# Will this change to a Trainium2 kernel pass its check?

The kernel runs 3 model parts in a row (qformer, siglip, santa) on the 8 cores of one Trainium2 chip. It is written with Tile and Bass and kept as a source tree under src/, which a build step joins into one file. The check builds it, runs it in the instruction-level simulator with the race detector on, and compares the outputs with a reference. The source before the change passes.

## The change

~~~diff
--- a/src/santa/load.py
+++ b/src/santa/load.py
@@ -1,9 +1,9 @@
 from concourse import bass
 def blocks(k, name):
     return k.ins["santa_" + name].rearrange("(j p) c -> p j c", p=128)
-def cache(k, name, t, st):
+def cache(k, name, t, st, seqs=slice(0, 12)):
     src = k.ins["santa_" + name][:, 0, :, :].rearrange("b (p i) e -> p b (i e)", i=4)
-    st.load(t, (t[:].rearrange("p b i e -> p b (i e)"), src))
+    st.load(t, (t[:].rearrange("p b i e -> p b (i e)")[:, seqs, :], src[:, seqs, :]))
 def new_weights(k, p, st):
     st.load(p.kv_raw, *[(p.kv_raw[:, :, 128 * n : 128 * n + 128], blocks(k, name)) for n, name in enumerate(("w_k", "w_v"))])
 def half(k, st, name, pair, i, queue=None):
--- a/src/schedule.py
+++ b/src/schedule.py
@@ -71,12 +71,12 @@
         qformer.self_half(k, p)
         st.after("o_0")
         qformer_load.cross(k, p, st)
+        extra = [*siglip_load.vectors(k, k.stack4), *santa_load.vectors(k, t, k.stack4)]
+        more_vectors(k, "vectors4", k.nc.sync, k.stack4, extra)
         qformer.first_out(k, p)
         qformer.cross_queries(k, p)
         st.after("v")
         qformer_load.late(k, p, st)
-        extra = [*siglip_load.vectors(k, k.stack4), *santa_load.vectors(k, t, k.stack4)]
-        more_vectors(k, "vectors4", k.nc.sync, k.stack4, extra)
         qformer_load.up_weights(k, p, st)
         qformer.cross_half(k, p)
         st.after("mix1")
@@ -110,17 +110,18 @@
         siglip.late_send(k, s)
         siglip.early_ffn(k, s)
         st.after("s_ye_0")
-        santa_load.cache(k, "v_past", t.v_nat, st)
+        santa_load.cache(k, "v_past", t.v_nat, st, slice(0, 6))
         siglip.late_up(k, s)
         last(k, s, t)
         st.after("t_h_0")
-        santa_load.half(k, st, "w_o", t.w_o, 0)
+        santa_load.cache(k, "v_past", t.v_nat, st, slice(6, 12))
         santa.new_weights(k, t)
         siglip.late_down(k, s)
         santa.queries_half(k, t)
         s.y[LATE].send(k, 0)
         st.after("t_q")
-        santa_load.half(k, st, "w_o", t.w_o, 1)
+        for i in range(2):
+            santa_load.half(k, st, "w_o", t.w_o, i)
         for _ in k.x.on_first(SP):
             store(k, k.outs[0], k.y0_all)
         santa.turn_keys(k, t)
~~~

## Review

The diff moves the vectors4 load ahead of qformer.first_out, splits the v_past load into two sequence slices, and moves the first w_o half behind t_q, where the second already stood, in src/schedule.py. What order of loads, compute steps and st.after calls surrounds the first of these hunks?

~~~text
$ cat -n src/schedule.py | sed -n '1,80p'
1	from src.common.arena import BF, Arena
2	from src.common.attend import Scratch
3	from src.common.consts import Consts
4	from src.common.exchange import SP, Exchanges
5	from src.common.lines import Section
6	from src.common.norm import Norm
7	from src.common.rows_out import natural, send, store
8	from src.common.setup import more_vectors, setup
9	from src.common.stream import Stream
10	from src.common.warm import Warm
11	from src.common.vectors import Columns, Stack
12	from src.qformer import layer as qformer
13	from src.qformer import load as qformer_load
14	from src.qformer.plan import Plan as QformerPlan
15	from src.santa import layer as santa
16	from src.santa import load as santa_load
17	from src.santa import residual as santa_residual
18	from src.santa.plan import Plan as SantaPlan
19	from src.siglip import layer as siglip
20	from src.siglip import load as siglip_load
21	from src.siglip import residual as siglip_residual
22	from src.siglip.config import EARLY, LATE
23	from src.siglip.pack import gains, pack
24	from src.siglip.plan import Plan as SiglipPlan
25	GATED = ("o_0", "v", "mix1", "x1_0", "y_1", "s_x0_0", "s_mix", "s_x1e_0", "s_ye_0", "t_h_0", "t_q")
26	class Memory:
27	    def __init__(self, a):
28	        self.kept = a.region("kept", 25 * 1024)
29	        self.early = a.region("early", 44544)
30	        self.outs = a.region("outs", 24576)
31	        self.siglip = a.region("siglip", 29120)
32	        self.siglip_out = a.region("siglip_out", 20736)
33	        self.work = a.region("work", 62 * 1024)
34	        self.last = self.work.again(36 * 1024)
35	class State:
36	    def __init__(self, tc, ins, outs):
37	        self.tc, self.nc, self.ins, self.outs = tc, tc.nc, ins, outs
38	        self.arena = Arena(self.nc)
39	        self.memory = m = Memory(self.arena)
40	        put = m.kept.put
41	        self.sems = {n: tc.alloc_semaphore("line_" + n) for n in ("pe", "act", "dve", "pool")}
42	        self.consts, self.norm, self.attn = Consts(self, put), Norm(put), Scratch(put)
43	        self.stack, self.stack2, self.stack3, self.stack4 = (Stack(put, f"stack{i}", n) for i, n in enumerate((3, 20, 48, 104)))
44	        columns = Columns(self.stack, self.stack2, self.stack3, self.stack4)
45	        self.col, self.wide, self.cols, self.col16 = columns.col, columns.wide, columns.cols, columns.col16
46	        self.stream, self.warm = Stream(self), Warm(put, BF)
47	        self.y0_all = self.nc.dram_tensor("y0_all", [256, 768], BF)
48	        self.y1_all = self.nc.dram_tensor("y1_all", [256, 1152], BF)
49	def between(k, p, s):
50	    with Section(k, "q_end") as sec:
51	        a = qformer.close(k, sec, p)
52	        siglip_residual.enter(k, sec, s, p.y0T, a)
53	    s.x0.send(k)
54	def last(k, s, t):
55	    with Section(k, "s_end") as sec:
56	        santa_residual.enter(k, sec, t, s.y1T, siglip.close(k, sec, s, EARLY, 0))
57	    t.h.send(k)
58	def run(tc, ins, outs):
59	    k = State(tc, ins, outs)
60	    m, st = k.memory, k.stream
61	    p, s, t = QformerPlan(m), SiglipPlan(m), SantaPlan(m)
62	    with tc.manual_schedule():
63	        halves = [*p.x, p.o, p.y, *s.halves(), t.h]
64	        names = ["k", "v", "mix1", "y0", "s_mix", "y1", "t_res", "t_q", "t_mix", "t_y", *[n for h in halves for n in h.names()]]
65	        shared = [*p.shared(), *s.shared(), *t.shared(), k.y0_all, k.y1_all]
66	        k.x = Exchanges(k, names, shared, GATED, m.kept.put)
67	        setup(k, p, lambda k, s_: (santa.tables(k, s_, t), siglip.weights_tail(k, s_, s)))
68	        qformer_load.first(k, p, st)
69	        qformer_load.later_vectors(k, k.stack3)
70	        more_vectors(k, "vectors3", k.nc.sync, k.stack3)
71	        qformer.self_half(k, p)
72	        st.after("o_0")
73	        qformer_load.cross(k, p, st)
74	        qformer.first_out(k, p)
75	        qformer.cross_queries(k, p)
76	        st.after("v")
77	        qformer_load.late(k, p, st)
78	        extra = [*siglip_load.vectors(k, k.stack4), *santa_load.vectors(k, t, k.stack4)]
79	        more_vectors(k, "vectors4", k.nc.sync, k.stack4, extra)
80	        qformer_load.up_weights(k, p, st)
~~~

Lines 72 to 79, the source before the change, show vectors4 behind st.after("v"), with the vectors of siglip and santa; the diff puts it behind st.after("o_0") and the loads of cross. The later hunks remain to be seen: what does src/schedule.py issue from line 80 on, around the v_past and w_o loads and the steps that use them?

~~~text
$ cat -n src/schedule.py | sed -n '80,150p'
80	        qformer_load.up_weights(k, p, st)
81	        qformer.cross_half(k, p)
82	        st.after("mix1")
83	        qformer_load.down_weights(k, p, st)
84	        santa_load.half(k, st, "w_q", t.w_q, 0)
85	        qformer.second_out(k, p)
86	        st.after("x1_0")
87	        siglip_load.loads(k, s, st)
88	        qformer.ffn(k, p)
89	        pack(k, s)
90	        st.after("y_1")
91	        siglip_load.out_weights(k, s, st, slice(0, 4))
92	        santa_load.half(k, st, "w_q", t.w_q, 1)
93	        st.meet(*p.shared())
94	        between(k, p, s)
95	        st.after("s_x0_0")
96	        siglip_load.out_weights(k, s, st, slice(4, 8))
97	        siglip_load.up_weights(k, s, st)
98	        siglip_load.out_rest(k, s, st)
99	        gains(k, s)
100	        siglip.attention(k, s)
101	        natural(k, "y0_rows", p.y0T, p.y0, 6, (6,))
102	        send(k, "y0", k.y0_all, p.y0)
103	        santa.query_weights(k, t, [h[:, 4, :] for h in s.hid])
104	        st.after("s_mix")
105	        siglip_load.down_weights(k, s, st)
106	        siglip.out(k, s)
107	        st.after("s_x1e_0")
108	        santa_load.cache(k, "k_past", t.k_nat, st)
109	        santa_load.new_weights(k, t, st)
110	        siglip.late_send(k, s)
111	        siglip.early_ffn(k, s)
112	        st.after("s_ye_0")
113	        santa_load.cache(k, "v_past", t.v_nat, st)
114	        siglip.late_up(k, s)
115	        last(k, s, t)
116	        st.after("t_h_0")
117	        santa_load.half(k, st, "w_o", t.w_o, 0)
118	        santa.new_weights(k, t)
119	        siglip.late_down(k, s)
120	        santa.queries_half(k, t)
121	        s.y[LATE].send(k, 0)
122	        st.after("t_q")
123	        santa_load.half(k, st, "w_o", t.w_o, 1)
124	        for _ in k.x.on_first(SP):
125	            store(k, k.outs[0], k.y0_all)
126	        santa.turn_keys(k, t)
127	        santa.send_residual(k, t)
128	        santa.attention_half(k, t)
129	        siglip.late_close(k, s)
130	        natural(k, "y1_rows", s.y1T, s.y1, 9, (6, 5))
131	        send(k, "y1", k.y1_all, s.y1)
132	        st.meet(*s.shared(), t.res_got, *t.h.all, t.q_got, t.kv_got, k.y0_all, *t.w_o, t.k_nat, t.v_nat, t.kv_raw)
133	        st.meet(*t.w_q, s.w_up, s.w_down, *s.w_o, *s.w_raw)
134	        santa.out_half(k, t)
135	        for _ in k.x.on_first(SP):
136	            store(k, k.outs[1], k.y1_all)
137	            santa.store(k, t, outs[2])
138	        k.x.close()
~~~

Line 113 loads t.v_nat once, before t_h_0, and line 132 meets t.v_nat and t.w_o; the change gives t.v_nat two loads and moves t.w_o after t_q. Line 9 imports Stream from src.common.stream. How do its load, after and meet key semaphores?

~~~text
$ cat -n src/common/stream.py | sed -n '1,60p'
1	SLOTS = 12
2	RUN = 768
3	def chunks(n, run=RUN):
4	    parts = -(-n // run)
5	    cuts = [n * i // parts for i in range(parts + 1)]
6	    return [slice(a, b) for a, b in zip(cuts, cuts[1:])]
7	class Stream:
8	    def __init__(self, k):
9	        self.k, self.turn, self.gate = k, 0, None
10	        self.ring = [k.tc.alloc_semaphore(f"ring{i}") for i in range(SLOTS)]
11	    def take(self):
12	        self.turn += 1
13	        return self.ring[(self.turn - 1) % SLOTS]
14	    def load(self, tensor, *parts, reads=(), run=RUN, queue=None):
15	        sem, queue = self.take(), queue or self.k.nc.sync
16	        gate, self.gate = self.gate, None
17	        tensors = [t[:] for t in (tensor, gate, *reads) if t is not None]
18	        pieces = [(v[..., c], x[..., c]) for v, x in parts for c in chunks(v.shape[-1], run)]
19	        with self.k.tc.tile_critical(name=f"load{self.turn}", done={(sem, 16 * len(pieces)): tensors}):
20	            if gate is not None:
21	                queue.keepalive_nop([queue.lower_ap(gate[:])])
22	            for view, source in pieces:
23	                queue.dma_start(out=view, in_=source).then_inc(sem, 16)
24	    def meet(self, *tensors):
25	        self.k.nc.sync.keepalive_nop([self.k.nc.sync.lower_ap(t[:]) for t in tensors])
26	    def after(self, event):
27	        self.gate = self.k.x.gates[event] if isinstance(event, str) else event
~~~

Stream.load takes ring semaphores 12 apart, puts the gate on the first load after st.after, and lists only tensor, gate and reads in done. Hazards so far: ring reuse, t.v_nat written twice, memory under t.w_o and vectors4. How does more_vectors, imported from src/common/setup.py at line 8 of the schedule, stage vectors4?

~~~text
$ cat -n src/common/setup.py | sed -n '1,60p'
1	from src.common.lines import Section
2	from src.qformer import heads
3	from src.qformer import load as qformer_load
4	def setup(k, p, tables):
5	    nc, c, act, sp, take = k.nc, k.consts, k.nc.scalar, k.nc.sync, k.stream.take
6	    half = c.masks(nc)
7	    with Section(k, "tokens") as s:
8	        for t, (view, source) in zip(p.x_nat, qformer_load.tokens(k, p)):
9	            sem = take()
10	            act.dma_start(out=view, in_=source).then_inc(sem, 16)
11	            s.counted(sem, 16, t)
12	        ones = s.dve.did(nc.vector.memset(c.ones[:], 1.0))
13	        s.hand(c.ones, ones)
14	        s.hand(k.warm.source, s.dve.did(nc.vector.memset(k.warm.source[:], 1.0)))
15	        s.dve.did(nc.vector.memset(c.twos[:], 2.0))
16	        k.pid_dve = nc.vector.partition_id()
17	        c.identity(k, s, ones)
18	    with Section(k, "setup") as s:
19	        k.pid = sp.partition_id()
20	        for i, (t, view, source) in enumerate(qformer_load.own_weights(k, p)):
21	            sem = take()
22	            sp.dma_start(out=view, in_=source).then_inc(sem, 16)
23	            s.counted(sem, 16, t)
24	            if i == 1:
25	                sem = take()
26	                for view, source in qformer_load.own_vectors(k, p, k.stack, half):
27	                    sp.dma_start(out=view, in_=source).then_inc(sem, 16)
28	                s.counted(sem, 16 * len(k.stack.parts), k.stack.raw)
29	        act.preload_act_table_set("natural_log_exp_and_others")
30	        c.fill(k, s)
31	        heads.zeros(k, s, p)
32	        for stack in (k.stack3, k.stack4):
33	            s.pool.settle()
34	            s.pool.did(nc.gpsimd.memset(stack.raw[:], 0.0))
35	        tables(k, s)
36	    qformer_load.norm_vectors(k, k.stack2)
37	    more_vectors(k, "vectors2", act, k.stack2)
38	def more_vectors(k, name, queue, stack, extra=()):
39	    parts, sem = [*stack.parts, *[x for _, *xs in extra for x in xs]], k.stream.take()
40	    with Section(k, name) as s:
41	        for view, source in parts:
42	            queue.dma_start(out=view, in_=source).then_inc(sem, 16)
43	        s.counted(sem, 16 * len(parts), stack.raw, *[t for t, *_ in extra])
~~~

Lines 38 to 43 show vectors4 writes stack.raw and every tile named by extra, so moving it before qformer.first_out is safe only if those tiles lie over nothing still live. Which tiles do siglip and santa vectors name, and where do the plans place them and t.v_nat, t.w_o?

~~~text
$ grep -rnE 'def vectors|v_nat|t\.w_o|self\.w_o|stack4|\.region\(|\.again\(|at\(|extra|vec|w_raw =|after=' src
src/main.py:4:    cols, rows, vec = (None, ALL), (ALL, None), (ALL,)
src/main.py:5:    spec = {"qformer_w_up": cols, "qformer_b_up": vec, "qformer_w_down": rows}
src/main.py:9:        spec |= {"siglip_w_" + n: cols, "siglip_b_" + n: vec}
src/main.py:12:    spec |= {"santa_w_k": rows, "santa_w_v": rows, "santa_k_past": past, "santa_v_past": past, "santa_w_o": cols, "santa_b_o": vec, "santa_w_q": cols, "santa_b_q": vec}
src/schedule.py:8:from src.common.setup import more_vectors, setup
src/schedule.py:11:from src.common.vectors import Columns, Stack
src/schedule.py:28:        self.kept = a.region("kept", 25 * 1024)
src/schedule.py:29:        self.early = a.region("early", 44544)
src/schedule.py:30:        self.outs = a.region("outs", 24576)
src/schedule.py:31:        self.siglip = a.region("siglip", 29120)
src/schedule.py:32:        self.siglip_out = a.region("siglip_out", 20736)
src/schedule.py:33:        self.work = a.region("work", 62 * 1024)
src/schedule.py:34:        self.last = self.work.again(36 * 1024)
src/schedule.py:43:        self.stack, self.stack2, self.stack3, self.stack4 = (Stack(put, f"stack{i}", n) for i, n in enumerate((3, 20, 48, 104)))
src/schedule.py:44:        columns = Columns(self.stack, self.stack2, self.stack3, self.stack4)
src/schedule.py:69:        qformer_load.later_vectors(k, k.stack3)
src/schedule.py:70:        more_vectors(k, "vectors3", k.nc.sync, k.stack3)
src/schedule.py:78:        extra = [*siglip_load.vectors(k, k.stack4), *santa_load.vectors(k, t, k.stack4)]
src/schedule.py:79:        more_vectors(k, "vectors4", k.nc.sync, k.stack4, extra)
src/schedule.py:113:        santa_load.cache(k, "v_past", t.v_nat, st)
src/schedule.py:117:        santa_load.half(k, st, "w_o", t.w_o, 0)
src/schedule.py:123:        santa_load.half(k, st, "w_o", t.w_o, 1)
src/schedule.py:132:        st.meet(*s.shared(), t.res_got, *t.h.all, t.q_got, t.kv_got, k.y0_all, *t.w_o, t.k_nat, t.v_nat, t.kv_raw)
src/common/norm.py:13:    s.dve.did(k.nc.vector.tensor_reduce(sums, w, mybir.AxisListType.X, ALU.add))
src/common/norm.py:15:    s.dve.did(k.nc.vector.tensor_scalar(sums, sums, -1.0 / n, None, ALU.mult))
src/common/norm.py:17:    return s.dve.did(k.nc.vector.tensor_scalar(w, w, sums, None, ALU.add))
src/common/norm.py:27:        a = dve.did(k.nc.vector.tensor_copy(high, flat(xb)))
src/common/norm.py:33:        a = dve.did(k.nc.vector.scalar_tensor_tensor(xb, over, -1.0 / (128 * self.n), xb, ALU.mult, ALU.add))
src/common/norm.py:36:        dve.wait(dve.did(k.nc.vector.tensor_copy(high, flat(xb))))
src/common/norm.py:37:        return dve.did(k.nc.vector.tensor_tensor(low, flat(xb), high, ALU.subtract))
src/common/norm.py:50:    scaled = dve.did(nc.vector.tensor_tensor(out, ps, gain, ALU.mult))
src/common/norm.py:69:        ins = k.nc.vector.tensor_tensor(out, ps, xb, ALU.add)
src/common/norm.py:95:    centered = dve.did(nc.vector.scalar_tensor_tensor(cen, over(mean, own), -1.0 / (128 * n), x, ALU.mult, ALU.add))
src/common/norm.py:104:    a = dve.did(nc.vector.tensor_tensor(sq, cen, cen, ALU.mult))
src/common/arena.py:14:    def at(self, name, shape, dtype, offset):
src/common/arena.py:20:        t = self.nc.alloc_sbuf_tensor_at(name, list(shape), dtype, offset=self.base + offset)
src/common/arena.py:35:        t, self.top = self.arena.at(name, shape, dtype, self.top)
src/common/lines.py:24:        engines = {"pe": nc.tensor, "act": nc.scalar, "dve": nc.vector, "pool": nc.gpsimd}
src/common/setup.py:12:        ones = s.dve.did(nc.vector.memset(c.ones[:], 1.0))
src/common/setup.py:14:        s.hand(k.warm.source, s.dve.did(nc.vector.memset(k.warm.source[:], 1.0)))
(114 lines in all)
~~~

The listing put m.last over the work region (line 34 of the schedule) but was cut before santa and siglip, so the tiles of extra and the places of t.v_nat and t.w_o are still unseen. Where does src/santa/plan.py, imported at line 18 of the schedule, place t.v_nat, t.w_o and its vector tiles?

~~~text
$ cat -n src/santa/plan.py | sed -n '1,60p'
1	from src.common.arena import BF, F32
2	from src.common.carry import Carried
3	from src.common.halves import Gathered
4	CUTS = (0, 9)
5	class Plan:
6	    def __init__(self, m):
7	        p = m.early.again().put
8	        self.kv_raw, self.w_kv = p("t_kv_raw", [128, 2, 256], BF), p("t_w_kv", [128, 2, 256], BF)
9	        self.w_q, self.w_o = ([p(f"t_{n}{i}", [128, 8, 256], BF) for i in range(2)] for n in ("w_q", "w_o"))
10	        p = m.kept.put
11	        self.row = p("t_row", [1, 256], BF)
12	        self.pick, self.mask = p("t_pick", [128, 12], BF), p("t_mask", [12, 192], BF)
13	        self.h_own = p("t_h_own", [128, 2, 96], BF)
14	        p = m.outs.again().put
15	        self.k_nat, self.v_nat = p("t_k_nat", [80, 12, 4, 128], BF), p("t_v_nat", [80, 12, 4, 128], BF)
16	        p = m.last.put
17	        self.kT = p("t_kT", [128, 12 * 321 + 48], BF)
18	        self.res_give, self.res_got = p("t_res_give", [128, 16 * 12], BF), p("t_res_got", [128, 8, 24], BF)
19	        self.h = Gathered(p, "t_h", CUTS, 12)
20	        self.b_q, self.b_kv = Carried(p, "c_t_q", 2), p("c_t_kv", [128, 2], F32)
21	        self.q_give, self.q_got = p("t_q_give", [128, 8, 24], BF), p("t_q_got", [128, 24, 24], BF)
22	        self.kv_give, self.kv_got = p("t_kv_give", [128, 8, 24], BF), p("t_kv_got", [128, 8, 24], BF)
23	        self.v_new = p("t_v_new", [128, 12], BF)
24	        self.v_rows, self.p_new = p("t_v_rows", [12, 128], BF), p("t_p_new", [12, 192], BF)
25	        self.pT = p("t_pT", [81, 4, 192], BF)
26	        self.rows = p("t_rows", [128, 2, 322], BF)
27	        self.mix_give, self.mix_all = p("t_mix_give", [128, 192], BF), p("t_mix_all", [128, 11, 192], BF)
28	        self.y, self.y_all = p("t_y", [96, 256], BF), p("t_y_all", [96, 8, 256], BF)
29	    def shared(self):
30	        return [self.res_got, *self.h.all, self.q_got, self.kv_got, self.mix_all, self.y_all]
~~~

Lines 16 to 20 put b_q and b_kv in m.last after kT, res_give, res_got and h; line 15 puts v_nat in the outs region. The work region holds other layers, too. Which tiles does src/qformer/plan.py, imported at line 14 of the schedule, put in work, early and outs, with what shapes?

~~~text
$ cat -n src/qformer/plan.py | sed -n '1,60p'
1	from src.common.arena import BF, F32
2	from src.common.attend import Rings
3	from src.common.carry import Carried
4	from src.common.halves import Gathered, Scattered
5	from src.common.norm import Residual
6	SELF = Rings(rows=(0, 1), shifted=(2, 3), sums=(5,), outputs=(4,))
7	CROSS = Rings(rows=(0, 1), shifted=(2, 3), sums=(5,), outputs=(4, 6))
8	TURN = (7, 0, 1, 2)
9	KEYS, VALUES = (6, 5), (4, 1)
10	CUTS = (0, 6)
11	class Plan:
12	    def __init__(self, m):
13	        p = m.early.put
14	        self.w_q, self.w_k, self.w_v, self.w_cq = (p(n, [128, 6, 128], BF) for n in ("w_q", "w_k", "w_v", "w_cq"))
15	        self.x_nat = [p("x_nat0", [96, 768], BF), p("x_nat1", [80, 768], BF), p("x_nat2", [80, 768], BF)]
16	        self.x_own = p("x_own", [32, 768], BF)
17	        self.mem_nat = [p("mem_nat0", [128, 4, 768], BF), p("mem_nat1", [128, 4, 640], BF)]
18	        self.w_ck, self.w_cv = (p(n, [128, 11, 192], BF) for n in ("w_ck", "w_cv"))
19	        self.memT = p("memT", [128, 11, 512], BF)
20	        p = m.outs.put
21	        self.w_o, self.w_co = p("w_o", [128, 1, 768], BF), p("w_co", [128, 8, 768], BF)
22	        p = m.kept.put
23	        self.y0T = p("y0T", [128, 6, 32], BF)
24	        self.y0 = p("y0", [32, 768], BF)
25	        p = m.work.put
26	        self.w_up = p("w_up", [128, 6, 384], BF)
27	        self.w_down = p("w_down", [128, 3, 768], BF)
28	        self.xT = p("xT", [128, 6, 256], BF)
29	        self.row_v = p("q_row_v", [1, 128], BF)
30	        self.masked_bias = p("masked_bias", [128, 2], F32)
31	        self.b_cq, self.b_up, self.b_co = Carried(p, "c_b_cq", 1), Carried(p, "c_b_up", 3), Carried(p, "c_b_co", 6)
32	        self.qz = p("qz", [128, 3, 128], BF)
33	        self.kT = p("kT", [128, 2, 512], BF)
34	        self.v = p("v", [128, 2, 4 * 128], BF)
35	        self.kT_self = p("kT_self", [128, 256], BF)
36	        self.v_self = p("v_self", [128, 2, 128], BF)
37	        self.k_give, self.v_give = ([p(f"{n}_give{h}", [128, 512], BF) for h in range(2)] for n in "kv")
38	        self.mix_give = p("mix_give", [128, 8, 32], BF)
39	        self.mix_got = p("mix_got", [128, 8, 32], BF)
40	        self.o = Scattered(p, "o", CUTS)
41	        self.xb = p("xb", [128, 6, 32], F32)
42	        self.res = Residual(p, "xb_terms", 6, 32)
43	        self.sums = p("q_sums", [128, 4], F32)
44	        self.r = p("r", [128, 6, 32], F32)
45	        x0 = Gathered(p, "x0", CUTS, 32)
46	        self.x = [x0, Gathered(p, "x1", CUTS, 32, x0.give)]
47	        self.hid = p("hid", [128, 3, 256], BF)
48	        self.y = Scattered(p, "y", (0, 4, 6))
49	    def shared(self):
50	        return [self.kT, self.v, self.mix_got, *self.o.got, *self.x[0].all, *self.x[1].all, *self.y.got]
~~~

Those lines put w_o and w_co in outs, where t_v_nat lies later, and k_give, o, x0 and more in work, the region that m.last belongs to. Hazards: both v_past slices name t_v_nat whole; the extra tiles may cover live qformer tiles; ring turns shift. Which tiles carry the extra vectors, and which lines use v_nat?

~~~text
$ grep -rnE 'Carried|\bb_kv\b|\.v_nat|^def vectors|return \[\(|return \[\*|put, self\.top|def again|def put|def settle|def counted|m\.(work|siglip_out|siglip|outs|early|kept|last)\b' src
src/schedule.py:40:        put = m.kept.put
src/schedule.py:66:        k.x = Exchanges(k, names, shared, GATED, m.kept.put)
src/schedule.py:113:        santa_load.cache(k, "v_past", t.v_nat, st)
src/schedule.py:132:        st.meet(*s.shared(), t.res_got, *t.h.all, t.q_got, t.kv_got, k.y0_all, *t.w_o, t.k_nat, t.v_nat, t.kv_raw)
src/common/arena.py:34:    def put(self, name, shape, dtype):
src/common/arena.py:38:    def again(self, offset=0):
src/common/lines.py:17:    def settle(self):
src/common/lines.py:32:    def counted(self, sem, total, *tensors):
src/common/attend.py:11:        return [*self.rows, *self.shifted, *self.sums, *self.outputs]
src/common/carry.py:5:class Carried:
src/qformer/plan.py:3:from src.common.carry import Carried
src/qformer/plan.py:13:        p = m.early.put
src/qformer/plan.py:20:        p = m.outs.put
src/qformer/plan.py:22:        p = m.kept.put
src/qformer/plan.py:25:        p = m.work.put
src/qformer/plan.py:31:        self.b_cq, self.b_up, self.b_co = Carried(p, "c_b_cq", 1), Carried(p, "c_b_up", 3), Carried(p, "c_b_co", 6)
src/qformer/load.py:7:    return [(t[:], k.ins["qformer_x"][lo:hi, :]) for t, (lo, hi) in zip(p.x_nat, ((0, 96), (96, 176), (176, 256)))]
src/qformer/load.py:31:    return [*parts, (p.row_v, p.row_v[:], k.ins["qformer_b_v"][own].unsqueeze(0))]
src/santa/projections.py:17:    s.hand(bank, s.dve.did(nc.vector.tensor_copy(p.b_kv[:], ps[:, 0:2])))
src/santa/projections.py:42:        b = s.dve.did(nc.vector.tensor_scalar(p.kv_give[:, :, 12 * n : 12 * n + 12], views[2 + n], p.b_kv[:, n : n + 1], None, ALU.add))
src/santa/plan.py:2:from src.common.carry import Carried
src/santa/plan.py:7:        p = m.early.again().put
src/santa/plan.py:10:        p = m.kept.put
src/santa/plan.py:14:        p = m.outs.again().put
src/santa/plan.py:15:        self.k_nat, self.v_nat = p("t_k_nat", [80, 12, 4, 128], BF), p("t_v_nat", [80, 12, 4, 128], BF)
src/santa/plan.py:16:        p = m.last.put
src/santa/plan.py:20:        self.b_q, self.b_kv = Carried(p, "c_t_q", 2), p("c_t_kv", [128, 2], F32)
src/santa/attention.py:68:            chain(nc, o[:, here], [(p.v_nat[:, seq, i, :], p.pT[0:80, i, here]) for i in range(4)], start=seq == 0, stop=False)
src/santa/load.py:11:def vectors(k, p, stack):
src/santa/load.py:19:    return [(p.row, (p.row[:], i["santa_b_o"][:].unsqueeze(0)))]
src/siglip/plan.py:3:from src.common.carry import Carried
src/siglip/plan.py:10:        p = m.siglip.put
src/siglip/plan.py:14:        p = m.early.again(24576).put
src/siglip/plan.py:16:        p = m.siglip_out.put
src/siglip/plan.py:18:        p = m.kept.put
src/siglip/plan.py:21:        p = m.work.again().put
src/siglip/plan.py:25:        self.b_pack, self.b_up = Carried(p, "c_s_pack", 4), Carried(p, "c_s_up", 5)
src/siglip/plan.py:36:        return [*self.x0.all, *self.x1[0].all, *self.x1[1].all, self.mix_got, *self.y[0].got, *self.y[1].got]
src/siglip/load.py:22:def vectors(k, stack):
~~~

The listing shows src/santa/load.py line 19 returning t.row, src/santa/attention.py line 68 reading v_nat, and b_kv written at src/santa/projections.py line 17; src/siglip/load.py line 22 starts the other vectors. Which tiles do those siglip vectors fill, and in which regions does src/siglip/plan.py place them?

~~~text
$ grep -rnE '(\bp|put)\("|m\.[a-z_]+\.(put|again)|^def vectors|return \[\(|return \[\*|stack\.|unsqueeze\(0\)|p\(f"' src/siglip
src/siglip/plan.py:10:        p = m.siglip.put
src/siglip/plan.py:11:        self.w_qkv = p("s_w_qkv", [128, 9, 4, 108], BF)
src/siglip/plan.py:12:        self.w_up = p("s_w_up", [128, 9, FF + REST], BF)
src/siglip/plan.py:13:        self.w_down = p("s_w_down", [128, 5, 1152], BF)
src/siglip/plan.py:14:        p = m.early.again(24576).put
src/siglip/plan.py:15:        self.w_raw = [p(f"s_raw_{n}", [128, 9, 144], BF) for n in ("q", "v", "k")]
src/siglip/plan.py:16:        p = m.siglip_out.put
src/siglip/plan.py:17:        self.w_o = [p("s_w_o0", [128, 4, 1152], BF), p("s_w_o1", [128, 5, 1152], BF)]
src/siglip/plan.py:18:        p = m.kept.put
src/siglip/plan.py:19:        self.y1T = p("s_y1T", [128, 9, 32], BF)
src/siglip/plan.py:20:        self.y1 = p("s_y1", [32, 1152], BF)
src/siglip/plan.py:21:        p = m.work.again().put
src/siglip/plan.py:24:        self.mix_got = p("s_mix_got", [128, 9, 32], BF)
src/siglip/plan.py:26:        self.qk = p("s_qk", [108, 4, 256], BF)
src/siglip/plan.py:27:        self.v = p("s_v", [128, 2, 144], BF)
src/siglip/plan.py:28:        self.mix_give, self.ext_give = p("s_mix_give", [128, 8, 32], BF), p("s_ext_give", [16, 8, 32], BF)
src/siglip/plan.py:29:        self.r = p("s_r", [128, 9, 32], F32)
src/siglip/plan.py:30:        self.xb = p("s_xb", [128, 9, 32], F32)
src/siglip/plan.py:31:        self.hid = [p(f"s_hid_{g}", [128, 5, 8 * w], BF) for g, w in zip("el", WIDTH)]
src/siglip/plan.py:36:        return [*self.x0.all, *self.x1[0].all, *self.x1[1].all, self.mix_got, *self.y[0].got, *self.y[1].got]
src/siglip/load.py:22:def vectors(k, stack):
src/siglip/load.py:25:        stack.add("s_" + n, i["siglip_" + n][:], 9)
src/siglip/load.py:26:    stack.add("s_pack", i["siglip_b_q"][:], 2, 72, spread=(0, 2))
src/siglip/load.py:27:    stack.add("s_pack", i["siglip_b_k"][:], 2, 72, spread=(1, 2))
src/siglip/load.py:28:    stack.add("s_pack", i["siglip_b_v"][:], 4, 36, start=72, spread=(0, 1))
src/siglip/load.py:29:    stack.add("s_b_up", i["siglip_b_up"][0:FF], 4)
src/siglip/load.py:30:    stack.add("s_b_up_rest", i["siglip_b_up"][FF:], 1, REST)
~~~

The lines shown give siglip vectors as stack.add rows without showing what, if anything, is returned; s_raw lies in early at 24576. Open: vectors4 takes its ring semaphore before late and runs behind o_0 rather than v. Which loads, and how many turns, does src/qformer/load.py, named in the schedule, take before vectors4?

~~~text
$ cat -n src/qformer/load.py | sed -n '1,75p'
1	from concourse import bass
2	def own_columns(pid):
3	    return bass.ds(pid // 2 * 192 + pid % 2 * 64, 128)
4	def blocks(k, name):
5	    return k.ins["qformer_" + name].rearrange("(j p) c -> p j c", p=128)
6	def tokens(k, p):
7	    return [(t[:], k.ins["qformer_x"][lo:hi, :]) for t, (lo, hi) in zip(p.x_nat, ((0, 96), (96, 176), (176, 256)))]
8	def own_vectors(k, p, stack, half):
9	    own = own_columns(k.pid)
10	    for name in ("b_k", "b_q"):
11	        stack.add("q_" + name, k.ins["qformer_" + name][own], 1)
12	    stack.add("mask", half[k.pid, :], 1)
13	    return stack.parts
14	def norm_vectors(k, stack):
15	    for n in ("b_o", "g_a", "b_a"):
16	        stack.add("q_" + n, k.ins["qformer_" + n][:], 6)
17	    for h in range(2):
18	        stack.add(f"q_b_ck{h}", k.ins["qformer_b_ck"][64 * h : 64 * h + 128], 1)
19	    return stack.parts
20	def later_vectors(k, stack):
21	    stack.add("q_b_cq", k.ins["qformer_b_cq"][own_columns(k.pid)], 1)
22	    for n in ("b_co", "g_c", "b_c", "b_down", "g_m", "b_m"):
23	        stack.add("q_" + n, k.ins["qformer_" + n][:], 6)
24	    stack.add("q_b_up", k.ins["qformer_b_up"][:], 3)
25	    rows, src = stack.reserve("q_b_cv", 8), k.ins["qformer_b_cv"].rearrange("(i c) -> i c", c=192)
26	    stack.parts += [(rows[0::2, :], src[:, 0:128]), (rows[1::2, 64:128], src[:, 128:192])]
27	    return stack.parts
28	def own_weights(k, p):
29	    own = own_columns(k.pid)
30	    parts = [(t, t[:], blocks(k, n)[:, :, own]) for n, t in (("w_k", p.w_k), ("w_q", p.w_q), ("w_v", p.w_v))]
31	    return [*parts, (p.row_v, p.row_v[:], k.ins["qformer_b_v"][own].unsqueeze(0))]
32	def first(k, p, st):
33	    x = k.ins["qformer_x"]
34	    st.load(p.w_o, (p.w_o[:, 0, :], k.ins["qformer_w_o"][own_columns(k.pid), :]))
35	    src = k.ins["qformer_mem"].rearrange("(p t) f -> p t f", t=4)
36	    for t, cols in zip(p.mem_nat, (slice(0, 768), slice(768, 1408))):
37	        st.load(t, (t[:], src[:, :, cols]))
38	    st.load(p.w_ck, (p.w_ck[:], blocks(k, "w_ck")))
39	    st.load(p.x_own, (p.x_own[0:12, :], x[bass.ds(k.pid * 12, 12), :]), (p.x_own[12:32, :], x[bass.ds(k.pid * 20 + 96, 20), :]))
40	def cross(k, p, st):
41	    st.load(p.w_cv, (p.w_cv[:], blocks(k, "w_cv")))
42	    st.load(p.w_cq, (p.w_cq[:], blocks(k, "w_cq")[:, :, own_columns(k.pid)]))
43	def out_weights(k, name, t, st):
44	    src = k.ins["qformer_" + name].rearrange("(j r) c -> r j c", r=192)
45	    st.load(t, *[(t[:, e::2, :], src[64 * e : 64 * e + 128, :, :]) for e in range(2)])
46	def late(k, p, st):
47	    out_weights(k, "w_co", p.w_co, st)
48	def up_weights(k, p, st):
49	    st.load(p.w_up, (p.w_up[:], blocks(k, "w_up")))
50	def down_weights(k, p, st):
51	    st.load(p.w_down, (p.w_down[:], blocks(k, "w_down")))
~~~

Lines 5 to 51, with setup.py lines 8 to 37, put vectors4 at turn 18 instead of 19, where it shares its semaphore with turn 6 (own vectors) and turn 30. Open: which load holds turn 30, and who waits for stack4, and where? This pattern lists st.load calls and uses of the stack's raw tile.

~~~text
$ grep -rnE 'st\.load\(|stack4|def (gains|pack|loads|out_rest|out_weights|up_weights|down_weights|turn)|stack\.raw|\.raw\b|in .*w_raw|^ +for .*: *$.*st' src
src/schedule.py:43:        self.stack, self.stack2, self.stack3, self.stack4 = (Stack(put, f"stack{i}", n) for i, n in enumerate((3, 20, 48, 104)))
src/schedule.py:44:        columns = Columns(self.stack, self.stack2, self.stack3, self.stack4)
src/schedule.py:78:        extra = [*siglip_load.vectors(k, k.stack4), *santa_load.vectors(k, t, k.stack4)]
src/schedule.py:79:        more_vectors(k, "vectors4", k.nc.sync, k.stack4, extra)
src/common/turn.py:2:def turn_blocks(k, views, bank, rows):
src/common/turn.py:9:def turn_back(k, views, bank, cols):
src/common/setup.py:28:                s.counted(sem, 16 * len(k.stack.parts), k.stack.raw)
src/common/setup.py:32:        for stack in (k.stack3, k.stack4):
src/common/setup.py:34:            s.pool.did(nc.gpsimd.memset(stack.raw[:], 0.0))
src/common/setup.py:43:        s.counted(sem, 16 * len(parts), stack.raw, *[t for t, *_ in extra])
src/common/vectors.py:5:        self.raw = put(name + "_raw", [rows, 128], dtype)
src/common/vectors.py:15:        out = self.raw[r0 : r0 + step * (rows - 1) + 1 : step, start : start + width]
src/common/vectors.py:21:        return self.raw[self.used - n : self.used, :]
src/common/vectors.py:22:    def turn(self, k, s, bank):
src/common/vectors.py:24:        a = s.pe.did(k.nc.tensor.transpose(ps, self.raw[:], k.consts.ident[0 : self.rows, 0 : self.rows]))
src/qformer/layer.py:61:        k.stack4.turn(k, s, 5)
src/qformer/inputs.py:5:def turn_x(k, s, p):
src/qformer/inputs.py:17:def turn_own(k, s, p, bank, vectors):
src/qformer/memory.py:7:def turn(k, s, p, groups):
src/qformer/load.py:34:    st.load(p.w_o, (p.w_o[:, 0, :], k.ins["qformer_w_o"][own_columns(k.pid), :]))
src/qformer/load.py:37:        st.load(t, (t[:], src[:, :, cols]))
src/qformer/load.py:38:    st.load(p.w_ck, (p.w_ck[:], blocks(k, "w_ck")))
src/qformer/load.py:39:    st.load(p.x_own, (p.x_own[0:12, :], x[bass.ds(k.pid * 12, 12), :]), (p.x_own[12:32, :], x[bass.ds(k.pid * 20 + 96, 20), :]))
src/qformer/load.py:41:    st.load(p.w_cv, (p.w_cv[:], blocks(k, "w_cv")))
src/qformer/load.py:42:    st.load(p.w_cq, (p.w_cq[:], blocks(k, "w_cq")[:, :, own_columns(k.pid)]))
src/qformer/load.py:43:def out_weights(k, name, t, st):
src/qformer/load.py:45:    st.load(t, *[(t[:, e::2, :], src[64 * e : 64 * e + 128, :, :]) for e in range(2)])
src/qformer/load.py:48:def up_weights(k, p, st):
src/qformer/load.py:49:    st.load(p.w_up, (p.w_up[:], blocks(k, "w_up")))
src/qformer/load.py:50:def down_weights(k, p, st):
src/qformer/load.py:51:    st.load(p.w_down, (p.w_down[:], blocks(k, "w_down")))
src/santa/layer.py:26:def turn_keys(k, p):
src/santa/load.py:6:    st.load(t, (t[:].rearrange("p b i e -> p b (i e)"), src))
src/santa/load.py:8:    st.load(p.kv_raw, *[(p.kv_raw[:, :, 128 * n : 128 * n + 128], blocks(k, name)) for n, name in enumerate(("w_k", "w_v"))])
src/santa/load.py:10:    st.load(pair[i], (pair[i][:], blocks(k, name)[:, 8 * i : 8 * i + 8, :]), queue=queue)
src/santa/keys.py:5:def turn(k, s, p, banks, groups=range(4)):
src/siglip/pack.py:5:def pack(k, p):
src/siglip/pack.py:25:def gains(k, p):
src/siglip/attention.py:17:def turn_values(k, s, p, ready):
src/siglip/load.py:4:def loads(k, p, st):
(50 lines in all)
~~~

The listing gives k.stack4.turn at src/qformer/layer.py line 61, with the transpose at src/common/vectors.py line 24; it was cut before siglip's st.load calls, so turn 30 is unanswered. Which loads does src/siglip/load.py take in turn, does any tile get two loads, and what does vectors return?

~~~text
$ cat -n src/siglip/load.py | sed -n '1,60p'
1	from src.siglip.config import FF, REST
2	def blocks(k, name):
3	    return k.ins["siglip_" + name].rearrange("(j p) c -> p j c", p=128)
4	def loads(k, p, st):
5	    gate = st.gate
6	    for t, name in zip(p.w_raw, ("w_q", "w_v", "w_k")):
7	        queue = k.nc.scalar if name == "w_v" else None
8	        st.gate = gate if queue else st.gate
9	        st.load(t, (t[:], blocks(k, name)), queue=queue)
10	def up_weights(k, p, st):
11	    st.load(p.w_up, (p.w_up[:], blocks(k, "w_up")))
12	def down_weights(k, p, st):
13	    src = k.ins["siglip_w_down"]
14	    st.load(p.w_down, (p.w_down[:, 0:4, :], src[0:FF, :].rearrange("(j p) c -> p j c", p=128)), (p.w_down[0:REST, 4, :], src[FF:, :]))
15	def out_weights(k, p, st, cores):
16	    w = k.ins["siglip_w_o"].rearrange("(r d) c -> d r c", r=8)
17	    t = p.w_o[cores.start // 4]
18	    st.load(t, (t[:, 0:4, :], w[0:128, cores, :]))
19	def out_rest(k, p, st):
20	    w, t = k.ins["siglip_w_o"], p.w_o[1]
21	    st.load(t, *[(t[16 * r : 16 * r + 16, 4, :], w[144 * r + 128 : 144 * r + 144, :]) for r in range(8)], run=1152)
22	def vectors(k, stack):
23	    i = k.ins
24	    for n in ("g_a", "b_a", "b_o", "g_m", "b_m", "b_down"):
25	        stack.add("s_" + n, i["siglip_" + n][:], 9)
26	    stack.add("s_pack", i["siglip_b_q"][:], 2, 72, spread=(0, 2))
27	    stack.add("s_pack", i["siglip_b_k"][:], 2, 72, spread=(1, 2))
28	    stack.add("s_pack", i["siglip_b_v"][:], 4, 36, start=72, spread=(0, 1))
29	    stack.add("s_b_up", i["siglip_b_up"][0:FF], 4)
30	    stack.add("s_b_up_rest", i["siglip_b_up"][FF:], 1, REST)
31	    return ()
~~~

The last lines answer the question: w_raw takes turns 23 to 25, s.w_o[1] gets two loads (turns 28 and 30) and vectors returns an empty tuple, so extra holds t.row alone. Open: Tile's rule for two loads of one tile, and which function holds layer.py line 61. Does the changed kernel pass the check?

## Verdict

1. The change issues vectors4 behind o_0 instead of v, splits v_past into two loads, and loads both w_o halves after t_q.
2. Memory: vectors4 fills stack4.raw and t.row (setup.py 39-43, siglip/load.py 31, santa/load.py 19), both in kept, so no work tile is overwritten. t_v_nat keeps its place in outs; its slices 0-6 and 6-12 are disjoint. w_o is met at schedule.py 132 before out_half at 134.
3. Ring: setup.py and the load files give vectors4 turn 18 (was 19) and w_co turn 19. Turn 18 shares its semaphore with turn 6 (own vectors, likely read in self_half before o_0) and turn 30 (out_rest, issued behind s_x0_0). stack4.turn is at qformer/layer.py 61, likely ahead of that event; the function around it was not read.
4. At the end v_past takes 34 and 35, w_o 36 and 37. Turns 35 and 36 keep the gates t_h_0 and t_q; 37 pairs with 25 (raw k), used before. Line 132 meets the late tiles before line 133 meets the older ones.
5. The risk that weighs most is v_nat's two writers: a reader or meet has to be ordered after both turn 34 and turn 35. Tile's rule was not read, so this stays open; s.w_o[1] is already loaded twice (turns 28 and 30) in the passing source, which makes a wait for both likely. t.row's waiter is also open.
6. Outcome weighed: it passes.

Forecast: passes.

## The check

~~~text
tile_stack_qformer_siglip_santa.py: 44 modules, 1765 lines
Relative error of output 0 in the simulator: 3.725e-03
Relative error of output 1 in the simulator: 5.032e-03
Relative error of output 2 in the simulator: 5.791e-03
1 passed
~~~

## What the pass rests on

The kernel passed, so v_nat's two loads are safe, and Tile's rule for two done entries on one tile remains unread. stream.py line 19 passes done to tile_critical. Where does the library describe what done makes later readers and writers wait for?

~~~text
$ grep -rnE 'def tile_critical|\bdone\b' lib/concourse/tile.py
(library or docs, not printed)
~~~

Lines 633, 650 and 2281 of lib/concourse/tile.py concern sends and barriers, so the rule for done is not shown there. Which other file or page of the libraries defines tile_critical and its done argument?

~~~text
$ grep -rnE tile_critical lib/concourse
(library or docs, not printed)
~~~

The listing points to lib/concourse/tile_rust.pyi line 849, where tile_critical is declared. What does the text there say a done entry orders, for a tensor that two sections both name?

~~~text
$ cat -n lib/concourse/tile_rust.pyi | sed -n '849,928p'
(library or docs, not printed)
~~~

Those lines give the signature of tile_critical without a rule for tensors named twice. Do the pages say whether a tensor written in the section but left out of done is refused, or is unguarded for later readers?

~~~text
$ grep -rnE 'done=|done = \{|`done`' docs
(library or docs, not printed)
~~~

The page docs/trainium-docs/programming-models/02-tile.md speaks of done at lines 118 to 160, and line 160 mentions a tensor left out. What is the full rule there for a left-out tensor and for a listed one?

~~~text
$ cat -n docs/trainium-docs/programming-models/02-tile.md | sed -n '145,166p'
(library or docs, not printed)
~~~

Lines 153 and 160 of the page bear on the question: with done, Tile holds later code that depends on how the body used a listed tile until that tile's value is reached, and an access to a hand-placed tensor that done omits is held until all work before it is finished. So the place of the second v_past load before its reader decides. Does the kernel fail when that load follows santa.attention_half?

The split is safe because the second v_past load stands before santa.attention_half in program order, so Tile makes the read of v_nat in src/santa/attention.py line 68 wait for that load too. Moved behind attention_half, with its gate, the load would be ordered after the read instead. Sequences 6 to 11 lie from 12288 + 6 * 1024 = 18432 bytes in outs, beyond w_co, which ends at 1536 + 12288 = 13824, so the read should find bytes that nothing wrote.

~~~diff
--- a/src/schedule.py
+++ b/src/schedule.py
@@ -113,8 +113,6 @@
         santa_load.cache(k, "v_past", t.v_nat, st, slice(0, 6))
         siglip.late_up(k, s)
         last(k, s, t)
-        st.after("t_h_0")
-        santa_load.cache(k, "v_past", t.v_nat, st, slice(6, 12))
         santa.new_weights(k, t)
         siglip.late_down(k, s)
         santa.queries_half(k, t)
@@ -127,6 +125,8 @@
         santa.turn_keys(k, t)
         santa.send_residual(k, t)
         santa.attention_half(k, t)
+        st.after("t_h_0")
+        santa_load.cache(k, "v_past", t.v_nat, st, slice(6, 12))
         siglip.late_close(k, s)
         natural(k, "y1_rows", s.y1T, s.y1, 9, (6, 5))
         send(k, "y1", k.y1_all, s.y1)
~~~

Likely a bad read: the build should succeed, and the simulator should stop at the matmul of src/santa/attention.py line 68, which reads t_v_nat at sequence 6 as uninitialized SBUF, with no race or deadlock named.

~~~text
tile_stack_qformer_siglip_santa.py: 44 modules, 1765 lines
E   concourse.bass_interp.WorkerFailure: Worker process crashed during simulation: 1 (exit code 1), 2 (exit code 1), 3 (exit code 1), 5 (exit code 1), 6 (exit code 1), 7 (exit code 1), 8 (exit code 1)
E   Worker 1 raised RuntimeError: Attempt to read data for sbuf tensor timed_kernel/t_v_nat_212 (id: 125) accessed memory that's uninitialized [len(self.mem_ids) = 156]
E   caused by RuntimeError: in instruction I-3606: OpDebugInfo(OpDebugInfoData { op_name: None, tensorizer_id: None, filename: Some("tile_stack_qformer_siglip_santa.py"), lineno: Some(47), bass_funcname: Some("common_matmul__chain"), kernel_name: Some("test_tile_stack_qformer_siglip_santa:timed_kernel"), 
E   (The other workers' errors are in this exception's `raised`, and on stderr.)
1 failed
~~~

## Why

In the changed src/schedule.py both v_past loads, sequences 0 to 5 and 6 to 11 of t_v_nat, stand before santa.attention_half, and src/santa/attention.py line 68 reads v_nat sequence by sequence. With the second load and its gate t_h_0 moved behind attention_half, worker 1 stopped in a chain matmul on uninitialized t_v_nat, so the pass depends on that order. The runs do not isolate the waits on the two loads' ring semaphores, the earlier vectors4, the shifted ring turns or the later w_o load; the pass shows them only together. In these runs t_v_nat held when its loads for all twelve sequences, one in the source before the change and two after it, stood before santa.attention_half, and failed when the load of sequences 6 to 11 stood behind it.

Read before the verdict: src/schedule.py:1-80, src/schedule.py:80-150, src/common/stream.py:1-60, src/common/setup.py:1-60, src/santa/plan.py:1-60, src/qformer/plan.py:1-60, src/qformer/load.py:1-75, src/siglip/load.py:1-60.
